# Will this change to a Trainium2 kernel pass its check?

The kernel runs 3 model parts in a row (mamba780, stable3, mt5d) on the 8 cores of one Trainium2 chip. It is written with Tile and Bass and kept as a source tree under src/, which a build step joins into one file. The check builds it, runs it in the instruction-level simulator with the race detector on, and compares the outputs with a reference. The source before the change passes.

## The change

~~~diff
--- a/src/mamba780/intake.py
+++ b/src/mamba780/intake.py
@@ -7,13 +7,14 @@
 def load(kit):
     nc, ins, m = kit.nc, kit.ins, {}
     rows = lambda name: ins["mamba780_" + name][:, :].rearrange("(p k) n -> p k n", k=KD)
-    m["x"] = kit.stream.fetch("m.x", [128, D], ins["mamba780_x"][:, :], BF16)
-    m["w_z"] = kit.stream.fetch("m.w_z", [128, KD, MINE], rows("w_z"), BF16)
+    m["x"] = kit.sbuf("m.x", [128, D], BF16)
+    nc.scalar.dma_start(out=m["x"][:], in_=ins["mamba780_x"][:, :])
     pid = kit.pid = nc.sync.partition_id()
+    m["w_val"] = kit.stream.fetch("m.w_val", [128, KD, MINE], rows("w_u")[:, :, ds(pid * MINE, MINE)], BF16)
     m["taps_rows"] = kit.sbuf("m.taps", [TAPS, 640], BF16)
     taps = ins["mamba780_taps"]
     kit.stream.load(m["taps_rows"], (m["taps_rows"][:, :MINE], taps[:, ds(pid * MINE, MINE)]), (m["taps_rows"][:, MINE:], taps[:, 3072:]))
-    m["w_val"] = kit.stream.fetch("m.w_val", [128, KD, MINE], rows("w_u")[:, :, ds(pid * MINE, MINE)], BF16)
+    m["w_z"] = kit.stream.fetch("m.w_z", [128, KD, MINE], rows("w_z"), BF16)
     m["g_a"] = small(kit, "g_a", KD, 0, BF16)
     nc.scalar.dma_start(out=m["g_a"][:], in_=ins["mamba780_g_a"][:].rearrange("(p k) -> p k", k=KD))
     m["w_dt"] = kit.sbuf("m.w_dt", [128, KD, H], BF16)
--- a/src/mt5d/ffn.py
+++ b/src/mt5d/ffn.py
@@ -17,9 +17,9 @@
     nc.vector.tensor_tensor(out=g1[:], in0=ps[:, 2:, :], in1=roots, op=ALU.mult)
     d["hid"] = kit.sbuf("d.hid", [128, 2, T], BF16)
     nc.vector.scalar_tensor_tensor(out=d["hid"][:], in0=g3[:], scalar=0.5, in1=g1[:], op0=ALU.mult, op1=ALU.mult)
-def send_hidden(kit, d):
+def send_hidden(kit, d, *more):
     d["every"] = kit.sbuf("d.all", [128, 8, 2 * T], BF16)
-    gather(kit, (d["every"][:], d["hid"][:].rearrange("p i t -> p (i t)"), "R p c -> S p R c"))
+    gather(kit, (d["every"][:], d["hid"][:].rearrange("p i t -> p (i t)"), "R p c -> S p R c"), *more)
 def down(kit, d):
     every = d["every"]
     ps = kit.bank(1, "d_down", [T, OUT])
--- a/src/mt5d/memory.py
+++ b/src/mt5d/memory.py
@@ -21,7 +21,7 @@
 def values(kit, d, r):
     if r == 0:
         d["vm"] = kit.sbuf("d.vm", [128, RT, MINE], BF16)
-    ps = kit.bank((3, 6, 7)[r % 3], f"vm_ps{r}", [128, MINE])
+    ps = kit.bank(2 + r % 2, f"vm_ps{r}", [128, MINE])
     over_k(kit, ps[:], [d["memT"][:, k, 128 * r : 128 * r + 128] for k in range(KD)], [d["w_cv"][:, k, :] for k in range(KD)])
     (kit.nc.vector.tensor_copy if r % 2 else kit.nc.scalar.copy)(d["vm"][:, r, :], ps[:])
 
--- a/src/schedule.py
+++ b/src/schedule.py
@@ -9,9 +9,7 @@
 def start(kit, m, s):
     m.update(intake.load(kit))
     intake.load_out(kit, m)
-    loads.pieces(kit, s, "k", 0, 1)
-    loads.projection(kit, s, "q")
-    loads.pieces(kit, s, "k", 1, 2)
+    loads.pieces(kit, s, "k", 0, 2)
 def mamba780(kit, m, s, d, y0):
     qkv.window(kit, s, 0)
     warm_bank(kit, 2, 12)
@@ -22,14 +20,14 @@
     intake.steps_row(kit, m)
     project.steps(kit, m)
     decay.steps(kit, m)
-    project.gates(kit, m)
+    project.channels(kit, m, project.LINKS, 2)
     intake.taps(kit, m)
-    project.channels(kit, m, project.LINKS, 2)
+    project.channels(kit, m, project.VALUES, 3)
     project.tapped(kit, m, project.LINKS, 2)
     decay.decays(kit, m)
+    decay.fades(kit, m)
+    project.gates(kit, m)
     project.gated(kit, m)
-    decay.fades(kit, m)
-    project.channels(kit, m, project.VALUES, 3)
     intake.scalars(kit, m)
     decay.links(kit, m)
     project.tapped(kit, m, project.VALUES, 3)
@@ -49,7 +47,7 @@
     keys.units(kit, s, 8, 16, banks=WIDE)
 def stable3(kit, s, d, y0):
     kit.stream.hold(norm.normed(kit, s, y0))
-    for name in "kv":
+    for name in "qkv":
         loads.projection(kit, s, name)
     loads.pieces(kit, s, "k", 4, 12)
     norm.residual(kit, s, y0)
@@ -61,10 +59,11 @@
     qkv.project(kit, s, "v")
     qkv.fresh(kit, s)
     attention(kit, s, d, y0)
-    warm_bank(kit, 4, 20)
+    warm_bank(kit, 4, 6)
     stable_out.output(kit, s, 0)
     gather(kit, stable_out.send_y(kit, s, 0))
-    stable_out.output(kit, s, 1)
+    memory.keys(kit, d, 0)
+    memory.keys(kit, d, 1)
 def attention(kit, s, d, y0):
     for name in ("S", "G", "P", "pn", "dg"):
         s[name] = {}
@@ -74,8 +73,6 @@
     scores.softmax(kit, s, 0)
     keys.units(kit, s, 20, 32)
     loads.pieces(kit, s, "v", 0, 4)
-    mt5d_loads.memory(kit, d)
-    mt5d_loads.heads(kit, d, "ck", "cv")
     loads.pieces(kit, s, "v", 4, 8)
     scores.scores(kit, s, 1)
     values.spread(kit, s, 0)
@@ -91,19 +88,17 @@
     values.summed(kit, s, 0)
     mt5d_loads.heads(kit, d, "q", "k", "v", "cq")
     mt5d_loads.hidden(kit, d)
+    mt5d_loads.memory(kit, d)
+    mt5d_loads.heads(kit, d, "ck", "cv")
     mt5d_loads.outward(kit, d, "o")
     mt5d_loads.outward(kit, d, "co")
     mt5d_loads.down(kit, d)
     out.store(kit, y0[:, :1536])
     values.spread(kit, s, 2)
-    memory.transposed(kit, d)
-    memory.keys(kit, d, 0)
-    memory.keys(kit, d, 1)
     values.summed(kit, s, 1)
-    for r in range(5):
-        memory.values(kit, d, r)
     values.summed(kit, s, 2)
     stable_out.gather_mix(kit, s)
+    memory.transposed(kit, d)
 def mt5d(kit, s, d):
     y1 = s["every0"][:].rearrange("p r c -> p (r c)")
     stream.turned(kit, d, y1, "g_a")
@@ -116,11 +111,12 @@
     warm_bank(kit, 1, 12)
     selfattn.softmax(kit, d)
     selfattn.mixed(kit, d)
-    stream.send_heads(kit, d, "d.all", stable_out.send_y(kit, s, 1))
-    warm_bank(kit, 2, 20)
+    stream.send_heads(kit, d, "d.all")
+    for r in range(5):
+        memory.values(kit, d, r)
+    warm_bank(kit, 4, 4)
     stream.add_heads(kit, d, d["w_o"])
-    for part in range(2):
-        stable_out.store(kit, s, part)
+    stable_out.store(kit, s, 0)
     warm_bank(kit, 2, 3)
     stream.turned(kit, d, stream.copied(kit, d), "g_c")
     stream.roots(kit, d, stream.halves(d))
@@ -129,7 +125,8 @@
     warm_bank(kit, 3, 2)
     cross.attend(kit, d)
     stream.send_heads(kit, d, "d.all2")
-    warm_bank(kit, 2, 20)
+    stable_out.output(kit, s, 1)
+    warm_bank(kit, 2, 6)
     stream.add_heads(kit, d, d["w_co"])
     warm_bank(kit, 2, 4)
     stream.turned(kit, d, stream.copied(kit, d), "g_m")
@@ -138,9 +135,10 @@
     ffn.project(kit, d)
     stream.roots_row(kit, d)
     ffn.hidden(kit, d)
-    ffn.send_hidden(kit, d)
-    warm_bank(kit, 2, 20)
+    ffn.send_hidden(kit, d, stable_out.send_y(kit, s, 1))
+    warm_bank(kit, 2, 14)
     ffn.down(kit, d)
+    stable_out.store(kit, s, 1)
     ffn.finish(kit, d)
 def run(kit):
     m, s, d = {}, {"raw_k": {}, "raw_v": {}, "kT": {}, "ps": {}, "win": {}}, {"w_down": {}}
~~~

## Review

The diff moves calls in src/schedule.py, among them loads, memory.keys, memory.values, stable_out.output, send_y and store. In which order did the stages run before?

~~~text
$ cat -n src/schedule.py | sed -n '1,80p'
1	from src.common.consts import late_consts
2	from src.common.exchange import gather
3	from src.common.matmul import warm_bank
4	from src.common.types import BF16, ORDERED
5	from src.mamba780 import decay, intake, mix, out, project
6	from src.mt5d import cross, ffn, loads as mt5d_loads, memory, selfattn, stream
7	from src.stable3 import keys, loads, norm, out as stable_out, qkv, scores, values
8	WIDE = (4, 5, 6, 7)
9	def start(kit, m, s):
10	    m.update(intake.load(kit))
11	    intake.load_out(kit, m)
12	    loads.pieces(kit, s, "k", 0, 1)
13	    loads.projection(kit, s, "q")
14	    loads.pieces(kit, s, "k", 1, 2)
15	def mamba780(kit, m, s, d, y0):
16	    qkv.window(kit, s, 0)
17	    warm_bank(kit, 2, 12)
18	    intake.normed(kit, m)
19	    loads.vectors(kit, s)
20	    mt5d_loads.gains(kit, d)
21	    warm_bank(kit, 6, 4)
22	    intake.steps_row(kit, m)
23	    project.steps(kit, m)
24	    decay.steps(kit, m)
25	    project.gates(kit, m)
26	    intake.taps(kit, m)
27	    project.channels(kit, m, project.LINKS, 2)
28	    project.tapped(kit, m, project.LINKS, 2)
29	    decay.decays(kit, m)
30	    project.gated(kit, m)
31	    decay.fades(kit, m)
32	    project.channels(kit, m, project.VALUES, 3)
33	    intake.scalars(kit, m)
34	    decay.links(kit, m)
35	    project.tapped(kit, m, project.VALUES, 3)
36	    decay.values(kit, m)
37	    mix.mixed(kit, m)
38	    out.gather_mix(kit, m)
39	    late_consts(kit)
40	    qkv.window(kit, s, 1)
41	    qkv.window(kit, s, 2)
42	    keys.units(kit, s, 0, 8, banks=WIDE)
43	    step = out.output(kit, m)
44	    kit.stream.hold(step)
45	    loads.pieces(kit, s, "k", 2, 4)
46	    out.gather_y(kit, m, y0)
47	    norm.scalars(kit, s)
48	    mt5d_loads.gain_columns(kit, d)
49	    keys.units(kit, s, 8, 16, banks=WIDE)
50	def stable3(kit, s, d, y0):
51	    kit.stream.hold(norm.normed(kit, s, y0))
52	    for name in "kv":
53	        loads.projection(kit, s, name)
54	    loads.pieces(kit, s, "k", 4, 12)
55	    norm.residual(kit, s, y0)
56	    qkv.project(kit, s, "q")
57	    qkv.turned(kit, s, "q")
58	    qkv.project(kit, s, "k")
59	    qkv.queries(kit, s)
60	    qkv.turned(kit, s, "k")
61	    qkv.project(kit, s, "v")
62	    qkv.fresh(kit, s)
63	    attention(kit, s, d, y0)
64	    warm_bank(kit, 4, 20)
65	    stable_out.output(kit, s, 0)
66	    gather(kit, stable_out.send_y(kit, s, 0))
67	    stable_out.output(kit, s, 1)
68	def attention(kit, s, d, y0):
69	    for name in ("S", "G", "P", "pn", "dg"):
70	        s[name] = {}
71	    s["mixT"] = kit.sbuf("s.mixT", [80, 4, 96], BF16)
72	    keys.units(kit, s, 16, 20)
73	    scores.scores(kit, s, 0)
74	    scores.softmax(kit, s, 0)
75	    keys.units(kit, s, 20, 32)
76	    loads.pieces(kit, s, "v", 0, 4)
77	    mt5d_loads.memory(kit, d)
78	    mt5d_loads.heads(kit, d, "ck", "cv")
79	    loads.pieces(kit, s, "v", 4, 8)
80	    scores.scores(kit, s, 1)
~~~

The old order of src/schedule.py:1-80 is shown: stable_out.output ran for both parts before mt5d. The next lines hold the rest of attention and mt5d from the diff. Which stages lie between the new places of output(1), memory.values, send_y(1) and store(1)?

~~~text
$ cat -n src/schedule.py | sed -n '80,159p'
80	    scores.scores(kit, s, 1)
81	    values.spread(kit, s, 0)
82	    scores.softmax(kit, s, 1)
83	    keys.units(kit, s, 32, 40)
84	    values.spread(kit, s, 1)
85	    keys.units(kit, s, 40, 48)
86	    loads.pieces(kit, s, "v", 8, 12)
87	    for part in range(2):
88	        loads.out_weights(kit, s, part)
89	    scores.scores(kit, s, 2)
90	    scores.softmax(kit, s, 2)
91	    values.summed(kit, s, 0)
92	    mt5d_loads.heads(kit, d, "q", "k", "v", "cq")
93	    mt5d_loads.hidden(kit, d)
94	    mt5d_loads.outward(kit, d, "o")
95	    mt5d_loads.outward(kit, d, "co")
96	    mt5d_loads.down(kit, d)
97	    out.store(kit, y0[:, :1536])
98	    values.spread(kit, s, 2)
99	    memory.transposed(kit, d)
100	    memory.keys(kit, d, 0)
101	    memory.keys(kit, d, 1)
102	    values.summed(kit, s, 1)
103	    for r in range(5):
104	        memory.values(kit, d, r)
105	    values.summed(kit, s, 2)
106	    stable_out.gather_mix(kit, s)
107	def mt5d(kit, s, d):
108	    y1 = s["every0"][:].rearrange("p r c -> p (r c)")
109	    stream.turned(kit, d, y1, "g_a")
110	    stream.roots(kit, d, [y1[:, :384], y1[:, 384:]])
111	    warm_bank(kit, 4, 3)
112	    selfattn.project(kit, d)
113	    stream.roots_row(kit, d)
114	    stream.begin(kit, d, y1)
115	    selfattn.scores(kit, d)
116	    warm_bank(kit, 1, 12)
117	    selfattn.softmax(kit, d)
118	    selfattn.mixed(kit, d)
119	    stream.send_heads(kit, d, "d.all", stable_out.send_y(kit, s, 1))
120	    warm_bank(kit, 2, 20)
121	    stream.add_heads(kit, d, d["w_o"])
122	    for part in range(2):
123	        stable_out.store(kit, s, part)
124	    warm_bank(kit, 2, 3)
125	    stream.turned(kit, d, stream.copied(kit, d), "g_c")
126	    stream.roots(kit, d, stream.halves(d))
127	    warm_bank(kit, 3, 3)
128	    cross.queries(kit, d)
129	    warm_bank(kit, 3, 2)
130	    cross.attend(kit, d)
131	    stream.send_heads(kit, d, "d.all2")
132	    warm_bank(kit, 2, 20)
133	    stream.add_heads(kit, d, d["w_co"])
134	    warm_bank(kit, 2, 4)
135	    stream.turned(kit, d, stream.copied(kit, d), "g_m")
136	    stream.roots(kit, d, stream.halves(d))
137	    warm_bank(kit, 3, 3)
138	    ffn.project(kit, d)
139	    stream.roots_row(kit, d)
140	    ffn.hidden(kit, d)
141	    ffn.send_hidden(kit, d)
142	    warm_bank(kit, 2, 20)
143	    ffn.down(kit, d)
144	    ffn.finish(kit, d)
145	def run(kit):
146	    m, s, d = {}, {"raw_k": {}, "raw_v": {}, "kT": {}, "ps": {}, "win": {}}, {"w_down": {}}
147	    with kit.tc.manual_schedule(engines=ORDERED):
148	        start(kit, m, s)
149	        y0 = kit.sbuf("s.y0", [128, 2560], BF16)
150	        mamba780(kit, m, s, d, y0[:, :1536])
151	        stable3(kit, s, d, y0)
152	        mt5d(kit, s, d)
~~~

The diff moves stable_out.output and store and gives gather in src/mt5d/ffn.py a second transfer. Where are SBUF tiles placed in src/, and which plan names the tiles s.every, d.all, d.vm, s.mixT and the weights?

~~~text
$ grep -rnE '"(every|s\.every|d\.all|d\.vm|d\.memT|s\.mix|s\.y|s\.w_o|d\.w_c|d\.hid|s\.w_q|m\.w_z|m\.w_val|m\.x)|def (sbuf|bank|gather|fetch|load|hold|place)\b|plan import|import plan' src
src/main.py:3:from src.common import plan as common
src/stable3/plan.py:1:from src.common.plan import ACTS, CONST, KT0, KT1, KT2, V0, V1, V2, WIN
src/stable3/plan.py:8:    "s.w_q": (KT2, 12800),
src/stable3/plan.py:21:    "s.y0": (_A, 5120),
src/stable3/plan.py:22:    "s.every1": (V2, 3584),
src/stable3/plan.py:35:    "s.mixT": (_A + 11008, 768),
src/stable3/plan.py:37:    "s.y0_": (_A + 12416, 192),
src/stable3/plan.py:38:    "s.y1_": (_A + 12608, 448),
src/stable3/plan.py:39:    "s.every0": (_A + 13056, 1536),
src/stable3/out.py:13:    y = s[f"y{part}"] = kit.sbuf(f"s.y{part}_", [B, width], BF16)
src/stable3/out.py:17:    s[f"every{part}"] = kit.sbuf(f"s.every{part}", [B, 8, (NEXT, REST)[part]], BF16)
src/stable3/out.py:18:    return s[f"every{part}"][:], s[f"y{part}"][:], "R p c -> S p R c"
src/stable3/out.py:21:    kit.nc.sync.dma_start(out=kit.outs[1][:, lo : lo + 8 * width], in_=s[f"every{part}"][:].rearrange("p r c -> p (r c)"))
src/mamba780/intake.py:7:def load(kit):
src/mamba780/intake.py:10:    m["x"] = kit.stream.fetch("m.x", [128, D], ins["mamba780_x"][:, :], BF16)
src/mamba780/intake.py:11:    m["w_z"] = kit.stream.fetch("m.w_z", [128, KD, MINE], rows("w_z"), BF16)
src/mamba780/intake.py:16:    m["w_val"] = kit.stream.fetch("m.w_val", [128, KD, MINE], rows("w_u")[:, :, ds(pid * MINE, MINE)], BF16)
src/mamba780/intake.py:33:    m["xres"] = kit.stream.fetch("m.xres", [128, OUT], kit.ins["mamba780_x"][:, ds(kit.pid * OUT, OUT)], BF16)
src/mamba780/intake.py:70:    xn = kit.sbuf("m.xn", [128, D], BF16)
src/mamba780/plan.py:1:from src.common.plan import ACTS, KT0, KT1, V2
src/mamba780/plan.py:5:    "m.w_val": (KT0 + 6144, 9216),
src/mamba780/plan.py:6:    "m.w_z": (KT0 + 15360, 9216),
src/mamba780/plan.py:20:    "m.x": (_B, 3072),
src/mamba780/plan.py:21:    "m.xn": (_B + 3072, 3072),
src/mamba780/plan.py:30:    "m.xres": (V2 + 17312, 384),
src/schedule.py:71:    s["mixT"] = kit.sbuf("s.mixT", [80, 4, 96], BF16)
src/schedule.py:108:    y1 = s["every0"][:].rearrange("p r c -> p (r c)")
src/schedule.py:119:    stream.send_heads(kit, d, "d.all", stable_out.send_y(kit, s, 1))
src/schedule.py:131:    stream.send_heads(kit, d, "d.all2")
src/schedule.py:149:        y0 = kit.sbuf("s.y0", [128, 2560], BF16)
src/common/kit.py:10:    def sbuf(self, name, shape, dtype, part=0):
src/common/kit.py:12:    def bank(self, number, name, shape, *dtype):
src/common/arena.py:15:    def sbuf(self, name, shape, dtype, part=0):
src/common/arena.py:20:    def bank(self, number, name, shape, dtype=F32):
src/common/stream.py:9:    def hold(self, step):
src/common/stream.py:11:    def load(self, tile, *pieces):
src/common/stream.py:21:    def fetch(self, name, shape, in_, dtype):
src/common/exchange.py:2:def gather(kit, *sends):
src/mt5d/stream.py:63:    d["every"] = kit.sbuf(place, [128, 8, 2 * T], BF16)
src/mt5d/stream.py:64:    gather(kit, (d["every"][:], d["mixT"][:].rearrange("p s t -> p (s t)"), "R p c -> S p R c"), *more)
(59 lines in all)
~~~

The diff, laid over the old lines src/schedule.py:107-144, shows that output(1) now runs after cross.attend, and send_y(1) and store(1) run near ffn.down. The grep shows s.every1 at V2, 3584 bytes (src/stable3/plan.py:22), and offsets for s.y1_. Which other s tiles share bytes with s.every1, s.mixT, the output weights and s.w_q?

~~~text
$ cat -n src/stable3/plan.py | sed -n '1,60p'
1	from src.common.plan import ACTS, CONST, KT0, KT1, KT2, V0, V1, V2, WIN
2	PIECE = 5120
3	_A = ACTS + 6880
4	SBUF = {
5	    "s.kT0": (KT0, 32768),
6	    "s.kT1": (KT1, 32768),
7	    "s.kT2": (KT2, 32768),
8	    "s.w_q": (KT2, 12800),
9	    "s.w_k": (KT2 + 12800, 12800),
10	    "s.xn": (KT2 + 25600, 3072),
11	    "s.hT": (KT2 + 28672, 3840),
12	    **{f"s.k{i}": (V1 + PIECE * i, PIECE) for i in range(4)},
13	    **{f"s.k{4 + i}": (V0 + PIECE * i, PIECE) for i in range(4)},
14	    **{f"s.k{8 + i}": (V2 + PIECE * i, PIECE) for i in range(4)},
15	    "s.w_v": (V1, 12800),
16	    **{f"s.win{i}": (WIN + 8256 * i, 8256) for i in range(3)},
17	    **{f"s.v{4 * i + q}": (at + PIECE * q, PIECE) for i, at in enumerate((V0, V1, V2)) for q in range(4)},
18	    "s.w_next": (KT0, 6144),
19	    "s.w_rest": (KT0 + 6144, 14336),
20	    "s.all": (ACTS, 6144),
21	    "s.y0": (_A, 5120),
22	    "s.every1": (V2, 3584),
23	    "s.q": (_A + 5120, 640),
24	    "s.k": (_A + 5760, 640),
25	    "s.v": (_A + 6400, 640),
26	    "s.knT": (_A + 7040, 768),
27	    "s.vn": (_A + 7808, 480),
28	    "s.turn": (_A + 8288, 768),
29	    "s.raw": (_A + 9056, 512),
30	    "s.p": (_A + 9568, 1024),
31	    "s.diag0": (CONST + 3808, 256),
32	    "s.diag1": (ACTS + 17472, 256),
33	    "s.diag2": (ACTS + 23840, 256),
34	    "s.o": (_A + 10848, 160),
35	    "s.mixT": (_A + 11008, 768),
36	    "s.res": (_A + 11776, 640),
37	    "s.y0_": (_A + 12416, 192),
38	    "s.y1_": (_A + 12608, 448),
39	    "s.every0": (_A + 13056, 1536),
40	    "s.rows": (_A + 14592, 1024),
41	    "s.turn_row": (_A + 15616, 64),
42	    "s.small": (_A + 15680, 768),
43	}
~~~

src/stable3/plan.py places s.w_rest at KT0 + 6144 for 14336 bytes, s.every1 at V2 for 3584, s.all at ACTS for 6144 and s.y1_ at ACTS + 19488. With output(1) moved behind cross.attend, these tiles may be in use later than before. Does any mt5d tile in the mt5d plan lie on those bytes?

~~~text
$ cat -n src/mt5d/plan.py | sed -n '1,70p'
1	from src.common.plan import ACTS, CONST, KT0, KT1, KT2, V0, WIN
2	_A = ACTS + 23328
3	SBUF = {
4	    "d.mem": (KT0 + 20480, 7680),
5	    "d.memT": (KT1, 7680),
6	    "d.w_ck": (KT0 + 28160, 2304),
7	    "d.w_cv": (KT0 + 30464, 2304),
8	    "d.kmT": (KT1 + 7680, 3840),
9	    "d.vm": (KT1 + 27648, 1920),
10	    "d.w_q": (KT1 + 12288, 2304),
11	    "d.w_k": (KT1 + 14592, 2304),
12	    "d.w_v": (KT1 + 16896, 2304),
13	    "d.w_cq": (KT1 + 19200, 2304),
14	    "d.w_gu": (KT1 + 21504, 6144),
15	    "d.w_o": (KT2, 12288),
16	    "d.w_co": (KT2 + 12288, 12288),
17	    "d.w_down": (V0, 3072),
18	    "d.down": (V0 + 3072, 192),
19	    "d.downs": (V0 + 3264, 1536),
20	        "d.xn": (WIN + 3072, 1536),
21	    "d.hT": (WIN + 4608, 1152),
22	    "d.qT": (WIN + 5760, 576),
23	    "d.kT": (WIN + 6336, 576),
24	    "d.v": (WIN + 6912, 384),
25	    "d.s": (WIN + 7296, 1152),
26	    "d.p": (WIN + 8448, 3840),
27	    "d.pT": (WIN + 12288, 2880),
28	    "d.mixT": (WIN + 15168, 384),
29	    "d.hid": (WIN + 15552, 384),
30	    "d.y": (WIN + 15936, 1536),
31	    **{f"d.g{i}": (WIN + 17472 + 768 * i, 768) for i in range(4)},
32	    "d.junk": (WIN + 20544, 768),
33	    "d.R": (WIN + 21312, 384),
34	    "d.all": (ACTS, 3072),
35	    "d.all2": (ACTS + 3072, 3072),
36	    "d.small": (_A, 512),
37	    "d.gain_rows": (ACTS + 19936, 1536),
38	}
~~~

src/mt5d/plan.py:4-37 puts no d tile on s.w_rest (KT0 + 6144 to + 20480), nor on s.every1 at V2, but d.all (ACTS, 3072) and d.all2 (ACTS + 3072, 3072) cover s.all (ACTS, 6144). Does stable_out.output(1), now after both are written, read s.all or a copy of it, and which bank does it use?

~~~text
$ cat -n src/stable3/out.py | sed -n '1,24p'
1	from src.common.exchange import gather
2	from src.common.matmul import over_k
3	from src.common.types import ALU, BF16
4	from src.stable3.config import NEXT, REST, B, E, H
5	def gather_mix(kit, s):
6	    s["all"] = kit.sbuf("s.all", [E, 8, H, B], BF16)
7	    gather(kit, (s["all"][:].rearrange("e r h b -> e r (h b)"), s["mixT"][:].rearrange("e h b -> e (h b)"), "R p c -> S p R c"))
8	def output(kit, s, part):
9	    name, width, at = (("w_next", NEXT, 0), ("w_rest", REST, NEXT))[part]
10	    every, w = s["all"], s[name]
11	    ps = kit.bank(2 + part, f"y1_ps{part}", [B, width])
12	    last = over_k(kit, ps[:], [every[:, k // H, k % H, :] for k in range(32)], [w[:, k, :] for k in range(32)])
13	    y = s[f"y{part}"] = kit.sbuf(f"s.y{part}_", [B, width], BF16)
14	    kit.nc.vector.tensor_tensor(out=y[:], in0=ps[:], in1=s["res"][:, at : at + width], op=ALU.add)
15	    return last
16	def send_y(kit, s, part):
17	    s[f"every{part}"] = kit.sbuf(f"s.every{part}", [B, 8, (NEXT, REST)[part]], BF16)
18	    return s[f"every{part}"][:], s[f"y{part}"][:], "R p c -> S p R c"
19	def store(kit, s, part):
20	    lo, width = ((0, NEXT), (8 * NEXT, REST))[part]
21	    kit.nc.sync.dma_start(out=kit.outs[1][:, lo : lo + 8 * width], in_=s[f"every{part}"][:].rearrange("p r c -> p (r c)"))
~~~

src/stable3/out.py:10-12 answers: output(1) reads s.all itself in all 32 products, into bank 3. After the change d.all and d.all2 are placed on those bytes first. How does Arena.sbuf in src/common/arena.py treat a new tile over an older one: does it free it, wait for its readers, or only note an address?

~~~text
$ cat -n src/common/arena.py | sed -n '1,50p'
1	from math import prod
2	from src.common.types import F32, PSUM, SIZE
3	BANK = 2048
4	SBUF_BYTES = 212_800
5	class Arena:
6	    def __init__(self, tc, stack, *plans):
7	        self.plan = {}
8	        for plan in plans:
9	            for name, (at, size) in plan.items():
10	                assert name not in self.plan, name
11	                assert at % 32 == 0 and at + size <= SBUF_BYTES, (name, at, size)
12	                self.plan[name] = (at, size)
13	        self.bytes = stack.enter_context(tc.tile_pool(name="arena", bufs=1))
14	        self.banks = stack.enter_context(tc.tile_pool(name="banks", bufs=1, space=PSUM))
15	    def sbuf(self, name, shape, dtype, part=0):
16	        at, size = self.plan[name]
17	        need = prod(shape[1:]) * SIZE[dtype]
18	        assert part + need <= size, (name, part, need, size)
19	        return self.bytes.tile(list(shape), dtype, name=name.replace(".", "_"), offset=at + part)
20	    def bank(self, number, name, shape, dtype=F32):
21	        assert prod(shape[1:]) * SIZE[dtype] <= BANK * (8 - number), (name, shape)
22	        return self.banks.tile(list(shape), dtype, name=name, offset=number * BANK)
~~~

src/common/arena.py:15-19 shows that Arena.sbuf checks only the plan bounds and passes an offset to the pool's tile, so the pool in lib/concourse decides. Where does the library handle overlapping offset tiles: implicit release at allocation, waits for release, or a refusal of a stale read?

~~~text
$ grep -rnE '(overlap|stale|released|deadlock|cycle).*(tile|releas|wait|alloc|slot|read)|(offset: int|offset=None|manual_schedule)' docs
(library or docs, not printed)
~~~

The grep in docs/ pointed to docs/trainium-docs/programming-models/02-tile.md, line 48, for tiles with hand-set offsets, which may overlap and whose first write waits for earlier tiles. What does that paragraph say of an older tile that is used again after the newer one is written: a cycle, a refusal or a read of foreign bytes?

~~~text
$ cat -n docs/trainium-docs/programming-models/02-tile.md | sed -n '44,68p'
(library or docs, not printed)
~~~

Line 48 of 02-tile.md says that the first write of a tile with a hand-set offset is held back until every tile written before it on those bytes has been used for the last time. So d.all would wait for output(1). Which engines does ORDERED list, and where is it used?

~~~text
$ grep -rnE 'ORDERED|tile_critical|issue_after|EngineType|def (over_k|warm_bank)|nc\.tensor\.' src
src/stable3/norm.py:15:    nc.tensor.matmul(turn[:].rearrange("p i n -> p (i n)"), lhsT=kit.consts.ones_row[:], rhs=s["turn_row"][:], start=True, stop=True)
src/stable3/values.py:13:                nc.tensor.matmul(wide[32 * b : 32 * b + 32, j - steps[0], :], lhsT=weights, rhs=pick, start=True, stop=True)
src/stable3/values.py:23:    nc.tensor.matmul(out[:], lhsT=s["dg"][i][:].rearrange("p c q b h -> p (c q b h)"), rhs=s["vn"][:, i, :], start=True, stop=False)
src/stable3/values.py:29:                nc.tensor.matmul(
src/stable3/values.py:36:    nc.tensor.transpose(flat[:, 0, :], o[:], kit.consts.ident[:])
src/stable3/scores.py:13:            nc.tensor.matmul(out[32 * h : 32 * h + 32, :, :], lhsT=win[:, at : at + 32], rhs=keys, start=b == 0, stop=b == PER - 1)
src/stable3/scores.py:15:    nc.tensor.matmul(gram[:], lhsT=s["win"][i][:E, :128, 0], rhs=s["knT"][:, i, :, :].rearrange("e h b -> e (h b)"), start=True, stop=True)
src/stable3/qkv.py:38:            nc.tensor.matmul(vn[32 * h : 32 * h + 32, i, :], lhsT=ident[:B, PER * i : PER * i + PER], rhs=v[:, h, :], start=True, stop=True)
src/mamba780/mix.py:7:        nc.tensor.matmul(out[:, i, :], lhsT=m["skips"][:, i, :], rhs=m["u2"][:, i, :], start=i == 0, stop=False)
src/mamba780/mix.py:10:        nc.tensor.matmul(out[low : low + 64, h // 2, :], lhsT=m["vdt"][:, h, :], rhs=m["link"][:, h, :], start=False, stop=h >= H - 2)
src/mamba780/mix.py:17:        nc.tensor.matmul(total[:], lhsT=sq[:, i, :], rhs=kit.consts.ones[:], start=i == 0, stop=i == 2)
src/mamba780/intake.py:37:    nc.tensor.matmul(wide[:], lhsT=kit.consts.ones_row[:], rhs=m["row"][:], start=True, stop=True)
src/mamba780/intake.py:61:    nc.tensor.matmul(wide[:], lhsT=kit.consts.halves[:], rhs=m["skip"][:], start=True, stop=True)
src/mamba780/decay.py:37:    nc.tensor.matmul(base[:], lhsT=m["u2"][:, PUT, :], rhs=m["u2"][:, GET, :], start=True, stop=True)
src/mamba780/decay.py:44:        nc.tensor.transpose(flat[:, i, :], m["u2"][:, i, :], kit.consts.ident[:])
src/schedule.py:4:from src.common.types import BF16, ORDERED
src/schedule.py:147:    with kit.tc.manual_schedule(engines=ORDERED):
src/common/stream.py:14:        with self.kit.tc.tile_critical(name=f"load{self.started}", done={(sem, 16 * len(pieces)): [tile[:]]}) as section:
src/common/matmul.py:1:def over_k(kit, out, left, right, first=True, last=True):
src/common/matmul.py:4:        step = kit.nc.tensor.matmul(out, lhsT=a, rhs=b, start=first and k == 0, stop=last and k == len(left) - 1, skip_group_check=not first)
src/common/matmul.py:10:        step = kit.nc.tensor.transpose(out[: block.shape[1], i, :rows], block, ident[:rows, :rows])
src/common/matmul.py:16:        kit.nc.tensor.matmul(out, lhsT=kit.consts.ident[:, :m], rhs=rhs, start=True, stop=True)
src/common/matmul.py:17:def warm_bank(kit, bank, times):
src/common/types.py:8:_ENGINE = mybir.EngineType
src/common/types.py:9:ORDERED = {_ENGINE.PE, _ENGINE.Activation, _ENGINE.DVE, _ENGINE.SP, _ENGINE.Pool}
src/mt5d/selfattn.py:22:        nc.tensor.matmul(s_ps[:, h, :], lhsT=d["qT"][:, h, :], rhs=d["kT"][:, h, :], start=True, stop=True)
src/mt5d/selfattn.py:46:        nc.tensor.matmul(out[rows, slot, :], lhsT=d["v"][:, E * h : E * h + E], rhs=pT[:, h, :], start=True, stop=True)
src/mt5d/cross.py:12:        kit.nc.tensor.matmul(s[:, lo:hi], lhsT=d["qT"][:, h, :], rhs=d["kmT"][:, h, lo:hi], start=True, stop=True)
src/mt5d/stream.py:11:        kit.nc.tensor.matmul(d["x"][:, i, :], lhsT=kit.consts.ident[:T, :T], rhs=x[:, HALF * i : HALF * i + HALF], start=True, stop=True)
src/mt5d/stream.py:35:    kit.nc.tensor.matmul(ps[:], lhsT=d["rs"].to_broadcast([T, 128]), rhs=kit.consts.ident32[:T, :T], start=True, stop=True)
~~~

The deciding consumer side is the d.all gather, which the grep over src/ put at src/mt5d/stream.py:63-64. Do send_heads and add_heads there write and then read d.all on the tensor engine, ahead of output(1)?

~~~text
$ cat -n src/mt5d/stream.py | sed -n '50,85p'
50	    nc, width = kit.nc, ps.shape[2]
51	    if scale is None:
52	        nc.vector.tensor_copy(out[:, 0::2, :], ps[:64, :, :])
53	        nc.scalar.copy(out[:, 1, :], ps[64:, 0, :])
54	    else:
55	        nc.vector.tensor_tensor(out=out[:, 0::2, :], in0=ps[:64, :, :], in1=scale[:64, :].unsqueeze(1).to_broadcast([64, 2, width]), op=ALU.mult)
56	        nc.vector.tensor_tensor(out=out[:, 1, :], in0=ps[64:, 0, :], in1=scale[64:, :], op=ALU.mult)
57	def take(kit, d, out):
58	    d["mixT"] = kit.sbuf("d.mixT", [128, 2, T], BF16)
59	    kit.nc.gpsimd.memset(d["mixT"][64:, 1, :], 0.0)
60	    kit.nc.vector.tensor_copy(d["mixT"][:, 0, :], out[:, 0, :])
61	    kit.nc.scalar.copy(d["mixT"][:64, 1, :], out[:64, 1, :])
62	def send_heads(kit, d, place, *more):
63	    d["every"] = kit.sbuf(place, [128, 8, 2 * T], BF16)
64	    gather(kit, (d["every"][:], d["mixT"][:].rearrange("p s t -> p (s t)"), "R p c -> S p R c"), *more)
65	def add_heads(kit, d, w):
66	    every = d["every"]
67	    left = [every[:, 2 * i, :T] for i in range(PAIRS)] + [every[:64, 2 * i, T:] for i in range(PAIRS)]
68	    for half, out in enumerate(halves(d)):
69	        cols = slice(HALF * half, HALF * half + HALF)
70	        step = over_k(kit, out, left, [w[:, 0, i, cols] for i in range(PAIRS)] + [w[:64, 1, i, cols] for i in range(PAIRS)], first=False)
71	    return step
~~~

src/common/types.py:9 lists PE among the ordered engines, and src/mt5d/stream.py:62-71 shows d.all filled by gather and read by over_k in add_heads. What remains is the write itself: does gather in src/common/exchange.py issue it where Tile sees the destination tile and must wait for s.all?

~~~text
$ cat -n src/common/exchange.py | sed -n '1,50p'
1	ALL = [list(range(8))]
2	def gather(kit, *sends):
3	    with kit.tc.collective(replica_groups=ALL, shared_outs=[every for every, _, _ in sends], sems=len(sends)) as link:
4	        due = [link.remote_dma_broadcast_einops(every, mine, remote_sem=came, repeat=how) for came, (every, mine, how) in zip(link.sems, sends)]
5	        for came, inc, (every, _, _) in zip(link.sems, due, sends):
6	            link.wait_inc(came, inc, acquire=[every])
~~~

src/common/exchange.py:2-6 answers that gather names d.all in shared_outs of tc.collective and in acquire of link.wait_inc, so Tile likely counts it as a write of the tile; the issuing engine was not shown. With PE ordered, the question is whether the wait of d.all for s.all closes a cycle through output(1).

## Verdict

1. Change: stable_out.output(1) moves from before mt5d to after cross.attend and send_heads "d.all2", src/schedule.py.
2. It still reads s.all in 32 products on PE (src/stable3/out.py:10-12). s.all is ACTS, 6144 bytes (src/stable3/plan.py:20). d.all is ACTS, 3072 and d.all2 is ACTS + 3072, 3072 (src/mt5d/plan.py:34-35): both lie on s.all.
3. Before: both outputs stood ahead of each d.all gather, so the last use of s.all came first and the overlap was harmless.
4. Now: send_heads fills d.all (src/mt5d/stream.py:62-64) through a collective that names it in shared_outs (src/common/exchange.py:3). Tile makes the first write of an overlapping tile wait for the last use of the earlier one. That last use is output(1). add_heads reads d.all on PE ahead of output(1), and PE is in ORDERED (src/common/types.py:9), so PE cannot issue output(1) first. Gather waits for output(1), output(1) stands behind add_heads, add_heads waits for gather: a cycle.
5. A bad read would need Tile to overlook the gather's write; likely it does not.
6. Closed: s.w_rest and s.every1 share no bytes with a d tile in src/mt5d/plan.py:4-37.
7. Open, lines not read: PSUM bank 3 against d["x"], banks 2 and 3 of memory.values, the reordered loads and their queue, the intake order, and the two-send gather. They weigh less than the cycle.

Forecast: deadlock.

## The check

~~~text
tile_stack_mamba780_stable3_mt5d.py: 37 modules, 1248 lines
E   concourse.bass_interp.DeadlockException: Deadlock detected!
E   Tile d_all_2815 (needed by I-2816, InstRemoteDMABroadcastHostgenTriggerAnt from src/common/exchange.py:3) is waiting for a slot of tag 'offset=188608 bytes=3072 bufs=1 align_bytes=32' of pool 'arena' (bufs=1); live tiles on the bytes of that tag's free slots: s_all_2574.
E   If tiles on the same bytes must be live at the same time, give one of them other bytes, for example with offset= or a larger ring window.
Core 0 deadlocked waiting for tile slot d_all_2815 (space=SB, bytes=393216, tag=Some("offset=188608 bytes=3072 bufs=1 align_bytes=32_arena_95")) in I-2816
(cores stuck: [0]; every core's waits and its program are in check.log)
1 failed
~~~

## Finding the cause

The check answered that the placement closes a cycle: d_all (188608, 3072 bytes) waits for the live tile s_all in I-2816, from src/common/exchange.py:3. New bytes for d.all and d.all2 are a candidate cure. Which regions does src/common/plan.py define, and how large are V1 and V2?

~~~text
$ cat -n src/common/plan.py | sed -n '1,40p'
1	CONST, KT0, KT1, KT2 = 0, 4096, 36864, 69632
2	WIN, V0, V1, V2, ACTS, END = 102400, 127168, 147648, 168128, 188608, 212800
3	SBUF = {
4	    "ident": (0, 256),
5	    "ident32": (256, 512),
6	    "upper": (768, 512),
7	    "late": (1280, 512),
8	    "causal": (1792, 384),
9	    "mask4": (2176, 32),
10	    "ones": (2208, 32),
11	    "minus_half": (2240, 32),
12	    "ones_row": (2272, 256),
13	    "halves": (2528, 256),
14	    "spread": (2784, 1024),
15	}
~~~

The message names the bytes at ACTS, and the tiles of the regions V0, V1 and V2 in the s and d plans are known already from src/stable3/plan.py and src/mt5d/plan.py. Which further lines of src/ place a tile in one of these regions or open a PSUM bank?

~~~text
$ grep -rnE '\b(V0|V1|V2)\b|\.bank\(|warm_bank\(' src
src/stable3/norm.py:9:    flat = kit.bank(5, "affine_t", [128, RUN, 2 * KD // RUN], BF16)
src/stable3/norm.py:14:    turn = kit.bank(4, "turn_ps", [128, 2, TURN])
src/stable3/norm.py:39:        flats.append(kit.bank(third, f"s_x_t{third}", [128, RUN, 128], BF16))
src/stable3/values.py:7:        wide = kit.bank(quarter % 2, f"spread_ps{i}{quarter}", [128, 4, 128])
src/stable3/values.py:21:    out = kit.bank(5, f"o_ps{i}", [128, E])
src/stable3/values.py:35:    flat = kit.bank(4, f"o_t{i}", [E, 1, 128], BF16)
src/stable3/plan.py:1:from src.common.plan import ACTS, CONST, KT0, KT1, KT2, V0, V1, V2, WIN
src/stable3/plan.py:12:    **{f"s.k{i}": (V1 + PIECE * i, PIECE) for i in range(4)},
src/stable3/plan.py:13:    **{f"s.k{4 + i}": (V0 + PIECE * i, PIECE) for i in range(4)},
src/stable3/plan.py:14:    **{f"s.k{8 + i}": (V2 + PIECE * i, PIECE) for i in range(4)},
src/stable3/plan.py:15:    "s.w_v": (V1, 12800),
src/stable3/plan.py:17:    **{f"s.v{4 * i + q}": (at + PIECE * q, PIECE) for i, at in enumerate((V0, V1, V2)) for q in range(4)},
src/stable3/plan.py:22:    "s.every1": (V2, 3584),
src/stable3/scores.py:6:    out = s["S"][i] = kit.bank(2, f"s_ps{i}", [128, STEPS, CHUNKS])
src/stable3/scores.py:14:    gram = s["G"][i] = kit.bank(4, f"gram_ps{i}", [128, 128])
src/stable3/qkv.py:8:    ps = s["ps"][name] = kit.bank(2 + "qkv".index(name), f"{name}_ps", [B, H, E])
src/stable3/qkv.py:22:    qT = kit.bank(0, "q_t", [E, H, B], BF16)
src/stable3/qkv.py:30:    kT = kit.bank(1, "kn_t", [E, H, B], BF16)
src/stable3/qkv.py:35:    vn = kit.bank(5, "vn_ps", [128, BLOCKS, E])
src/stable3/out.py:11:    ps = kit.bank(2 + part, f"y1_ps{part}", [B, width])
src/stable3/keys.py:11:    flat = kit.bank(bank, f"k_t{n}", [E, 8, 128], BF16)
src/mamba780/mix.py:5:    out = kit.bank(1, "mix_ps", [128, 3, 128])
src/mamba780/mix.py:15:    total = kit.bank(0, "ss_ps", [128, 1])
src/mamba780/intake.py:37:    wide = kit.bank(5, "row_ps", [128, 2 * H])
src/mamba780/intake.py:46:    flat = kit.bank(4, "taps_t", [128, 5, TAPS], BF16)
src/mamba780/intake.py:57:    flat = kit.bank(5, "gain_t", [128, 1, 4], BF16)
src/mamba780/intake.py:61:    wide = kit.bank(4, "skip_ps", [128, 3])
src/mamba780/intake.py:79:        flat = kit.bank(half, f"x_t{half}", [128, 6, 128], BF16)
src/mamba780/decay.py:19:    run_ps = kit.bank(5, "run_ps", [128, H])
src/mamba780/decay.py:23:    wide = kit.bank(4, "run_wide", [128, H, 128])
src/mamba780/decay.py:36:    base = kit.bank(2, "link_ps", [128, 128])
src/mamba780/decay.py:42:    flat = kit.bank(3, "val_t", [128, 3, 128], BF16)
src/mamba780/project.py:8:    m["dt_ps"] = kit.bank(5, "dt_ps", [128, 6])
src/mamba780/project.py:11:    u = kit.bank(bank, f"u_ps{bank}", [128, len(tiles), 128])
src/mamba780/project.py:17:    out = kit.bank(bank, f"tap_ps{bank}", [128, len(tiles), 128])
src/mamba780/project.py:25:    z = m["z_ps"] = kit.bank(0, "z_ps", [128, 3, 128])
src/mamba780/plan.py:1:from src.common.plan import ACTS, KT0, KT1, V2
src/mamba780/plan.py:23:    "m.w_o": (V2, 9216),
src/mamba780/plan.py:24:    "m.fade": (V2 + 9216, 3072),
src/mamba780/plan.py:25:    "m.link": (V2 + 12288, 1536),
(84 lines in all)
~~~

src/common/plan.py:2 gives V1 from 147648 to 168128, 20480 bytes; the listing, cut at 40 of 84 lines, shows on V1 the s.k0 to s.k3, s.w_v and s.v4 to s.v7 tiles. Another slot cycle may hide in PSUM. Which banks do src/mt5d tiles use, d["x"] among them, against bank 3 of output(1) and banks 2 and 3 of memory.values?

~~~text
$ grep -rnE '\.bank\(|d\["x"\]|V1' src/mt5d
src/mt5d/selfattn.py:13:    v_ps = d["v_ps"] = kit.bank(3, "d_v", [T, MINE])
src/mt5d/selfattn.py:20:    s_ps = d["s_ps"] = kit.bank(4, "d_s", [T, H, T])
src/mt5d/selfattn.py:39:    flat = kit.bank(5, "d_p_t", [T, H, T], BF16)
src/mt5d/selfattn.py:43:    out = kit.bank(1, "d_mix", [128, 2, T])
src/mt5d/cross.py:10:    s = d["cs"][h] = kit.bank(2 + 2 * (h % 2), f"d_cs{h}", [T, SRC])
src/mt5d/cross.py:26:    flat = kit.bank(0, f"d_cp_t{h}", [128, RT, 128], BF16)
src/mt5d/cross.py:42:    d["cmix"] = kit.bank(1, "d_cmix", [128, 2, T])
src/mt5d/stream.py:9:    d["x"] = kit.bank(6, "d_stream", [T, 2, 512])[:, :, :HALF]
src/mt5d/stream.py:11:        kit.nc.tensor.matmul(d["x"][:, i, :], lhsT=kit.consts.ident[:T, :T], rhs=x[:, HALF * i : HALF * i + HALF], start=True, stop=True)
src/mt5d/stream.py:13:    return [d["x"][:, i, :] for i in range(2)]
src/mt5d/stream.py:17:    flat = kit.bank(0, "d_x_t", [128, KD, 128], BF16)
src/mt5d/stream.py:33:    ps = kit.bank(5, "d_roots", [128, T])
src/mt5d/stream.py:45:    ps = kit.bank(bank, f"across{bank}", [128, 2, width])
src/mt5d/memory.py:8:        flat = kit.bank((3, 6, 7)[k % 3], f"mem_t{k}", [128, RT, 128], BF16)
src/mt5d/memory.py:16:        ps = kit.bank((3, 6, 7)[(2 * half + slot) % 3], f"km_ps{half}{slot}", [n, 320])
src/mt5d/memory.py:24:    ps = kit.bank(2 + r % 2, f"vm_ps{r}", [128, MINE])
src/mt5d/ffn.py:8:    ps = d["gu"] = kit.bank(1, "d_gu", [128, 4, T])
src/mt5d/ffn.py:25:    ps = kit.bank(1, "d_down", [T, OUT])
src/mt5d/loads.py:10:    flat = kit.bank(4, "gains_t", [128, KD, 4], BF16)
~~~

The grep answered for src/mt5d: d["x"] opens at bank 6, memory.values at 2 or 3, and no line there names V1. The question left is whether moving d.all and d.all2 to V1 removes the slot cycle.

The scheduler names d_all at offset 188608 (ACTS), 3072 bytes, needed by the broadcast of src/common/exchange.py:3, with s_all live on the same bytes. src/stable3/plan.py:20 puts s.all at ACTS for 6144 bytes; src/mt5d/plan.py:34-35 puts d.all and d.all2 on its two halves. The change moved stable_out.output(kit, s, 1) in src/schedule.py from stable3 to after send_heads "d.all2", and src/stable3/out.py:10-12 still reads s.all there. The broadcast into d.all waits for that last read; on PE the products of output(1) stand behind add_heads, which reads d.all. Neither can start. The stages on V1, s.v4 to s.v7 among them, end in attention by the schedule, before mt5d, so V1 can hold both gathers.

~~~diff
--- a/src/mt5d/plan.py
+++ b/src/mt5d/plan.py
@@ -1,4 +1,4 @@
-from src.common.plan import ACTS, CONST, KT0, KT1, KT2, V0, WIN
+from src.common.plan import ACTS, CONST, KT0, KT1, KT2, V0, V1, WIN
 _A = ACTS + 23328
 SBUF = {
     "d.mem": (KT0 + 20480, 7680),
@@ -31,8 +31,8 @@
     **{f"d.g{i}": (WIN + 17472 + 768 * i, 768) for i in range(4)},
     "d.junk": (WIN + 20544, 768),
     "d.R": (WIN + 21312, 384),
-    "d.all": (ACTS, 3072),
-    "d.all2": (ACTS + 3072, 3072),
+    "d.all": (V1, 3072),
+    "d.all2": (V1 + 3072, 3072),
     "d.small": (_A, 512),
     "d.gain_rows": (ACTS + 19936, 1536),
 }
~~~

The build should no longer stop at d_all, since s.all keeps ACTS to itself until output(1) has read it. The kernel likely then passes on all 8 cores; the reordered loads and the two-send gather in ffn.send_hidden were not read in full and are the remaining risk.

~~~text
tile_stack_mamba780_stable3_mt5d.py: 37 modules, 1248 lines
Relative error of output 0 in the simulator: 3.911e-03
Relative error of output 1 in the simulator: 4.921e-03
Relative error of output 2 in the simulator: 7.563e-03
1 passed
~~~

The fix was run again with one part left out at a time (lines of the changed kernel):
- src/mt5d/plan.py:1: needed; without it: E   NameError: name 'V1' is not defined
- src/mt5d/plan.py:34: needed; without it: E   concourse.bass_interp.DeadlockException: Deadlock detected!

## Why

The change moved stable_out.output(kit, s, 1) in src/schedule.py behind the send_heads calls for d.all and d.all2, yet src/stable3/out.py:10-12 still reads s.all there. By src/stable3/plan.py:20 and src/mt5d/plan.py:34-35, d.all and d.all2 lay on the two halves of s.all at ACTS. The broadcast into d.all waited for s.all; on PE, listed in ORDERED, output(1) stood behind add_heads, which reads d.all. Tile's scheduler stopped the build, naming d_all waiting and s_all live. With both gathers on V1 the check passed; with the part at line 34 left out, it deadlocked. No run varies the order on PE alone or tests d.all2 alone. In these runs, d.all on the bytes of s.all held with output(1) written before the d.all gather and failed with it written after; the later place held with d.all and d.all2 on V1.

Read before the verdict: src/schedule.py:1-80, src/schedule.py:80-159, src/stable3/plan.py:1-60, src/mt5d/plan.py:1-70, src/stable3/out.py:1-24, src/common/arena.py:1-50, docs/trainium-docs/programming-models/02-tile.md:44-68, src/mt5d/stream.py:50-85, src/common/exchange.py:1-50.
